# Will this change to a Trainium2 kernel pass its check?

The kernel runs 3 model parts in a row (retnet, hunyuan, clip) on the 8 cores of one Trainium2 chip. It is written with Tile and Bass and kept as a source tree under src/, which a build step joins into one file. The check builds it, runs it in the instruction-level simulator with the race detector on, and compares the outputs with a reference. The source before the change passes.

## The change

~~~diff
--- a/src/common/memory.py
+++ b/src/common/memory.py
@@ -96,7 +96,7 @@
         "cond": "4", "mod": "6055", "heads": "7", "tp": "012", "qk": "34", "vv": "56", "tq": "7", "first_max": "013501351701",
         "s": "017010101017017017", "st": "24", "pv": "6", "memT": "62", "kT": "6", "vectors": "0",
         "own": "12", "mixT": "3", "acc": "012", "cq": "01", "css": "2", "cs": "34730147", "ctp": "5", "cpv": "6", "m2T": "2",
-        "co": "017", "mean": "3", "gate": "56", "var": "4", "bup": "7", "up": "012345", "x2": "67", "dn": "012345",
+        "co": "017", "mean": "3", "gate": "67", "var": "4", "bup": "7", "up": "012345", "x2": "67", "dn": "012345",
     },
     "clip": {"t": "120", "mm": "345", "s": "67"},
 }
--- a/src/hunyuan/ffn.py
+++ b/src/hunyuan/ffn.py
@@ -5,6 +5,7 @@
 from src.common.norm import centred, feature_sum, rsqrt_ln
 from src.common.order import scoped
 from src.hunyuan.config import D, HALF, HT, KT, NT, OWN, RUN, SL
+FIRST_PIECE = 3
 HALVES = 2
 @scoped
 def centre(L):
@@ -76,12 +77,14 @@
     dst = L.hid[:, ht, 3 * hf:3 * hf + 3, :].rearrange("p i (r j) -> p r i j", r=8)
     nc.scalar.activation(dst, u[:].rearrange("p r (i j) -> p r i j", j=16), ACT.Gelu_apprx_tanh, bias=L.bup[:, ht:ht + 1])
 @scoped
-def up_first(L, meanwhile):
+def up_first(L, between, meanwhile):
     ups = [L.bank("up", [128, 8, HALF]) for _ in range(HT)]
     for kt in range(KT):
         for ht in range(HT):
             product(L.nc, ups[ht][:], [up_pair(L, 0, ht, kt)], opens=kt == 0, closes=kt == KT - 1)
-    meanwhile()
+        if kt == FIRST_PIECE - 1:
+            between(L)
+    meanwhile(L)
     for ht in range(HT):
         up_finish(L, ups[ht], 0, ht)
 @scoped
--- a/src/hunyuan/layer.py
+++ b/src/hunyuan/layer.py
@@ -10,7 +10,7 @@
     text_bias, text_copy, text_norm, text_scale, text_share, text_turn, turn_mix2,
 )
 from src.hunyuan.ffn import (
-    COLUMNS, HALVES, alloc_ffn, centre, deviation, down_columns, down_finish, down_matmul, gate_rows, hand_rows, own_gate,
+    COLUMNS, FIRST_PIECE, HALVES, alloc_ffn, centre, deviation, down_columns, down_finish, down_matmul, gate_rows, hand_rows, own_gate,
     move_gate, parts_sent, prepare_up, residual_rows, send_part, split_gate, up_first, up_second,
 )
 from src.hunyuan.loads import load_attention, load_cross, load_down, load_ffn
@@ -87,7 +87,7 @@
     load_ffn(L)
 def second_norm(L, open_next):
     centre(L)
-    for i, (k0, k1) in enumerate(((0, 3), (3, KT))):
+    for i, (k0, k1) in enumerate(((0, FIRST_PIECE), (FIRST_PIECE, KT))):
         L.block.broadcast(L.cAll[0][:, :, k0:k1, :], L.cT[:, 0, k0:k1, :], f"c{i}", repeat="R p m t -> S p R m t")
     deviation(L)
     L.block.broadcast(L.rall[:], L.rstd[:], "rall", repeat="R p t -> S p R t")
@@ -99,12 +99,13 @@
     alloc_ffn(L)
     L.warm_pe(6, 4)
     prepare_up(L)
+    up_first(L, gate, residual_rows)
+def gate(L):
     finish_mod(L, 5)
     split_gate(L)
     for g in (0, 4, 8):
         gate_rows(L, g)
     own_gate(L)
-    up_first(L, lambda: residual_rows(L))
 def open_last(L, landing, slots):
     L.recv = [L.tile("recv", [128, 8, SL], BF) for _ in range(NT)]
     L.block = L.exchange.open([*L.recv, *landing], numbered(part=NT, sent=HALVES) + slots, reads=NT, stream="last")
--- a/src/hunyuan/plan.py
+++ b/src/hunyuan/plan.py
@@ -8,7 +8,7 @@
 """
 ORDER_OUTPUT = "km0 km1 gain share f2 base w73 mix0 w71 mix1 o0 o1 o2 load"
 ORDER_CROSS = """
-cq0 bco cq1 cn0 mod3 cq2 cn1 cs0 cq3 cn2 cs1 cT0 cs2 w22 cv0 cn3 cT1 f3 cs3 w32 cv1 cT2 w22 mT0 cv2 cT3
-co0 cv3 mT1 co1 mT2 mod5 co2
+cq0 bco cq1 cn0 mod3 cq2 cn1 cs0 cq3 cn2 cs1 cT0 cs2 w22 cv0 cn3 cT1 cs3 w32 cv1 cT2 w22 mT0 cv2 cT3
+co0 cv3 mT1 co1 mT2 f3 w41 co2 mod5
 """
 
~~~

## Review

The change moves the gate work between the third and fourth k-tile of the first up product, moves gate banks from 56 to 67, and edits ORDER_CROSS. This look asks for the bank table in src/common/memory.py.

~~~text
$ cat -n src/common/memory.py | sed -n '80,150p'
80	}
81	def check(stage, names):
82	    full = {"r": "retnet", "h": "hunyuan", "c": "clip"}
83	    spans = [(*AREAS[".".join(full.get(part, part) for part in name.split("."))], name) for name in names.split()]
84	    spans.sort()
85	    for (at, size, name), (start, _, other) in zip(spans, [*spans[1:], (END, 0, "the end")]):
86	        assert at % 32 == 0 and at + size <= start, (stage, name, other)
87	for item in STAGES.items():
88	    check(*item)
89	BANKS = {
90	    "retnet": {
91	        "v_ps": "076000", "g_ps": "543226", "qk_ps": "212613", "st_ps": "27175724", "mix_ps": "045341", "mixT_ps": "534660",
92	        "o_ps": "175767", "x1_ps": "532323", "u_ps": "454545", "hidT_ps": "111113", "d_ps": "0270" + 4 * "0267" + "6734",
93	        "sum_ps": "7",
94	    },
95	    "hunyuan": {
96	        "cond": "4", "mod": "6055", "heads": "7", "tp": "012", "qk": "34", "vv": "56", "tq": "7", "first_max": "013501351701",
97	        "s": "017010101017017017", "st": "24", "pv": "6", "memT": "62", "kT": "6", "vectors": "0",
98	        "own": "12", "mixT": "3", "acc": "012", "cq": "01", "css": "2", "cs": "34730147", "ctp": "5", "cpv": "6", "m2T": "2",
99	        "co": "017", "mean": "3", "gate": "56", "var": "4", "bup": "7", "up": "012345", "x2": "67", "dn": "012345",
100	    },
101	    "clip": {"t": "120", "mm": "345", "s": "67"},
102	}
~~~

This look asks what src/hunyuan/ffn.py does in gate_rows, own_gate, split_gate and residual_rows, and which tiles and engines each line names.

~~~text
$ cat -n src/hunyuan/ffn.py | sed -n '1,80p'
1	import concourse.bass as bass
2	from src.common.handover import rows_to_dies
3	from src.common.matmul import accumulate, add_up, product, split, turn
4	from src.common.names import ACT, ALU, AX, BF, each
5	from src.common.norm import centred, feature_sum, rsqrt_ln
6	from src.common.order import scoped
7	from src.hunyuan.config import D, HALF, HT, KT, NT, OWN, RUN, SL
8	HALVES = 2
9	@scoped
10	def centre(L):
11	    nc = L.nc
12	    mean = L.bank("mean", [128, OWN])
13	    feature_sum(nc, mean[:], L.ones[:], [L.x2b[:, m, :] for m in range(KT)])
14	    for hf in range(2):
15	        ts = slice(HALF * hf, HALF * hf + HALF)
16	        centred(nc, L.cT[:, hf, :, :], mean[:, ts], L.x2T[:, :, ts], D)
17	@scoped
18	def deviation(L):
19	    nc = L.nc
20	    nc.vector.tensor_tensor(L.csq[:], L.cT[:], L.cT[:], ALU.mult)
21	    var = L.bank("var", [128, OWN])
22	    feature_sum(nc, var[:], L.ones[:], [L.csq[:, :, m, :] for m in range(KT)])
23	    rsqrt_ln(nc, L.rstd[:], var[:], 1.0 / D, L.eps)
24	def alloc_ffn(L):
25	    L.part = {}
26	    L.hid = L.tile("hid", [128, HT, NT, 128], BF)
27	    L.o = [area.tile("o", [128, SL], BF) for area in (L.areas["o_a"], L.areas["o_b"]) for _ in range(NT // 2)]
28	@scoped
29	def prepare_up(L):
30	    nc = L.nc
31	    s3, L.bup = L.tile("s3", [128, KT, 2], BF), L.tile("bup", [128, HT])
32	    split(nc, s3, L.modT[:, KT:2 * KT])
33	    bps = L.bank("bup", [128, HT, 2])
34	    for kt in range(KT):
35	        cols = [L.wup.row(kt)[:, 128 * ht:128 * ht + 128] for ht in range(HT)]
36	        accumulate(nc, [(bps[:, ht, :], w, s3[:, kt, :], ht == kt == 0, kt == KT - 1) for ht, w in enumerate(cols)])
37	        nc.vector.tensor_scalar(L.wup.row(kt), L.wup.row(kt), L.modT[:, 2 * KT + kt:2 * KT + kt + 1], None, ALU.mult)
38	    nc.vector.tensor_reduce(L.bup[:], bps[:], AX.X, ALU.add)
39	    nc.vector.tensor_tensor(L.bup[:], L.bup[:], L.vecT[:, L.vcol["b_up"]:L.vcol["b_up"] + HT], ALU.add)
40	def split_gate(L):
41	    L.gate = L.tile("gate", [128, D])
42	    L.m5 = L.tile("m5", [128, KT, 2], BF)
43	    split(L.nc, L.m5, L.modT[:, 3 * KT:4 * KT])
44	@scoped
45	def gate_rows(L, g):
46	    nc = L.nc
47	    n = min(4, KT - g)
48	    ps = L.bank("gate", [128, 4, 128])
49	    for i in range(n):
50	        product(nc, ps[:, i, :], [(L.m5[:, g + i, j:j + 1].to_broadcast([128, 128]), L.ident[:]) for j in range(2)])
51	    nc.scalar.copy(L.gate[:, 128 * g:128 * (g + n)], ps[:, 0:n, :].rearrange("p a b -> p (a b)"))
52	@scoped
53	def own_gate(L):
54	    pid = L.program.rank(L.nc.scalar)
55	    L.gsl = L.tile("gsl", [128, SL])
56	    L.nc.scalar.copy(L.gsl[:], L.gate[:, bass.ds(pid * SL, SL)])
57	@scoped
58	def residual_rows(L):
59	    nc = L.nc
60	    gb = L.tile("gb5", [128, KT])
61	    b0 = L.vcol["b_down"]
62	    nc.vector.tensor_tensor(gb[:], L.modT[:, 3 * KT:4 * KT], L.vecT[:, b0:b0 + KT], ALU.mult)
63	    xb = L.tile("xb", [128, KT, OWN], BF)
64	    nc.vector.tensor_tensor(xb[:], L.x2T[:], each(gb[:], OWN), ALU.add)
65	    for m0, m1 in ((0, 6), (6, KT)):
66	        tp = L.bank("x2", [128, 8, 128], BF)
67	        turn(nc, tp, [xb[:, m, :] for m in range(m0, m1)], L.ident)
68	        nc.scalar.copy(L.x2rows[:, 128 * m0:128 * m1], tp[0:OWN, 0:m1 - m0, :].rearrange("p a b -> p (a b)"))
69	    L.second.broadcast(L.x2tok[:], L.x2rows[:], "x2", rearrange="R (t j) (S n) -> S (R j) t n", sizes={"j": 16, "n": SL})
70	def up_pair(L, hf, ht, kt):
71	    return L.wup.row(kt)[:, 128 * ht:128 * ht + 128], L.cAll[hf][:, :, kt, :]
72	def up_finish(L, up, hf, ht):
73	    nc = L.nc
74	    u = L.scratch("u3", [128, 8, HALF])
75	    nc.vector.tensor_tensor(u[:], up[:], L.rall[:, :, HALF * hf:HALF * hf + HALF], ALU.mult)
76	    dst = L.hid[:, ht, 3 * hf:3 * hf + 3, :].rearrange("p i (r j) -> p r i j", r=8)
77	    nc.scalar.activation(dst, u[:].rearrange("p r (i j) -> p r i j", j=16), ACT.Gelu_apprx_tanh, bias=L.bup[:, ht:ht + 1])
78	@scoped
79	def up_first(L, meanwhile):
80	    ups = [L.bank("up", [128, 8, HALF]) for _ in range(HT)]
~~~

The bank table gives mod "6055", up "012345", gate "56" before the change, bup "7", x2 "67". up_first takes six up banks before between(L) runs finish_mod(L, 5). This look asks where layer.py opens and finishes the mod groups.

~~~text
$ cat -n src/hunyuan/layer.py | sed -n '1,75p'
1	from src.common.exchange import numbered
2	from src.common.handover import own_rows
3	from src.common.names import ACT, BF
4	from src.common.order import known_at_end, run_words
5	from src.common.planner import Cost, act, mm
6	from src.hunyuan.attn import alloc_attention, alloc_mix, exp_scores, first_max, max_row, score_max, share_mix, weigh_values
7	from src.hunyuan.config import D, E, H, HALF, HT, KT, M_TXT, NT, OWN, RUN, SL
8	from src.hunyuan.cross import (
9	    add_b_co, alloc_cross, co_part, cq_group, cq_norm, cross_scores, cross_turn, cross_values, text_gain, text_kv,
10	    text_bias, text_copy, text_norm, text_scale, text_share, text_turn, turn_mix2,
11	)
12	from src.hunyuan.ffn import (
13	    COLUMNS, HALVES, alloc_ffn, centre, deviation, down_columns, down_finish, down_matmul, gate_rows, hand_rows, own_gate,
14	    move_gate, parts_sent, prepare_up, residual_rows, send_part, split_gate, up_first, up_second,
15	)
16	from src.hunyuan.loads import load_attention, load_cross, load_down, load_ffn
17	from src.hunyuan.mod import LATE, finish_mod, part_mod2, share_late, share_mod2
18	from src.hunyuan.oproj import o_group, residual_base, turn_mix
19	from src.hunyuan.plan import ORDER_ATTENTION, ORDER_CROSS, ORDER_HEADS, ORDER_OUTPUT
20	from src.hunyuan.qkv import (
21	    alloc_qkv_phase, ln_apply, ln_stats, qk_bias, qk_norm, qk_rms, qk_turn, qkv_matmul, turn_tiles, v_bias, v_matmul,
22	)
23	from src.hunyuan.vectors import setup_constants, turn_head_vectors, turn_vectors
24	STEPS = {
25	    "t": turn_tiles, "s": ln_stats, "a": ln_apply, "q": qkv_matmul, "v": v_matmul, "z": qk_bias, "b": v_bias, "n": qk_rms,
26	    "m": qk_norm, "k": qk_turn, "h": turn_head_vectors,
27	    "own": lambda L: own_tokens(L), "part": lambda L, _: part_mod2(L), "mod": lambda L, i: share_mod2(L) if i == 2 else share_late(L, i), "e": first_max,
28	    "E": exp_scores, "V": weigh_values, "M": score_max, "R": max_row, "X": share_mix,
29	    "w": lambda L, bank, n: L.warm_pe(bank, n), "memT": text_turn, "memC": text_copy,
30	    "kv": text_kv, "kz": text_bias, "kn": text_norm, "km": text_scale, "vec": turn_vectors, "f": finish_mod, "base": residual_base, "mix": turn_mix,
31	    "gain": text_gain, "share": text_share,
32	    "o": lambda L, i: o_group(L, 4 * i),
33	    "cq": cq_group, "bco": add_b_co, "cn": cq_norm, "cs": cross_scores, "cT": cross_turn, "cv": cross_values,
34	    "load": load_cross, "sg": split_gate, "mT": turn_mix2, "co": co_part,
35	}
36	def early_exchanges(L):
37	    L.m2 = L.tile("m2", [128, 8, KT])
38	    return [L.m2], ["m2", "m2_read"]
39	def open_first(L):
40	    L.late = {i: L.tile(f"late{i}", [128, 8, n * KT]) for i, n in LATE.items()}
41	    L.Kall = L.tile("Kall", [128, 8, 2, M_TXT], BF)
42	    L.Vall = L.tile("Vall", [128, 8, 2, 2, E + 1], BF)
43	    L.mixg = [L.tile(f"mixg{hf}", [HALF, 8, SL], BF) for hf in range(2)]
44	    L.own = L.tile("own", [OWN, D], BF)
45	    landing = [*L.late.values(), L.Kall, L.Vall, *L.mixg, L.own]
46	    L.block = L.first = L.exchange.open(landing, ["m3", "m5", "own", "k", "v", "mix0", "mix1"], reads=1, stream="ffn")
47	def own_tokens(L):
48	    own_rows(L.block, L.own[:], L.x, "own", RUN)
49	    L.block.release("own")
50	def prepare(L):
51	    alloc_qkv_phase(L)
52	    setup_constants(L)
53	def heads(L, more):
54	    alloc_attention(L)
55	    run_words(L, ORDER_HEADS, STEPS | more)
56	def attention(L):
57	    nc = L.nc
58	    L.kc = L.tile("kc", [128, 2, M_TXT], BF)
59	    L.vc = L.tile("vc", [128, 2, 2, E + 1], BF)
60	    nc.gpsimd.memset(L.vc[:, :, :, E:E + 1], 1.0)
61	    nc.gpsimd.memset(L.kc[64:128, :, :], 0.0)
62	    L.xpT = L.tile("xpT", [128, KT, OWN])
63	    L.x1T = L.tile("x1T", [128, KT, OWN])
64	    L.x1b = L.tile("x1b", [128, KT, OWN], BF)
65	    L.mixT = L.tile("mixT", [128, KT, OWN], BF)
66	    alloc_mix(L)
67	    load_attention(L)
68	    with nc.named_scope("self_attention"):
69	        run_words(L, ORDER_ATTENTION, STEPS)
70	def output(L):
71	    L.nc.scalar.preload_act_table_set("natural_log_exp_and_others")
72	    run_words(L, ORDER_OUTPUT, STEPS)
73	def open_second(L):
74	    L.rstd = L.tile("rstd", [128, OWN])
75	    L.qc = L.tile("qc", [E, H, OWN], BF)
~~~

The up and mod strings both hold bank 5, so a mod tile finished after the up tiles open is a possible cycle of waits. This look asks where finish_mod is defined, and which lines of src/ mention mod groups or ask for the mod bank.

~~~text
$ grep -rnE 'finish_mod|start_mod|open_mod|"mod"|mod_group|mod[0-9]|modT|\.mod\b' src
src/hunyuan/config.py:27:    "hrows": "early", "m01": "m01", "mod01": "m01", "m2": "m2", "own": "own", "memx": "memx", "memT": "memT", "w_ck": "w_ck", "w_cv": "w_cv",
src/hunyuan/config.py:42:PLACED = "w_o_a w_o_b w_mod01 w_mod2 w_mod345 w_qkv w_cq w_co_a w_co_b w_up w_down o_a o_b"
src/hunyuan/layer.py:17:from src.hunyuan.mod import LATE, finish_mod, part_mod2, share_late, share_mod2
src/hunyuan/layer.py:27:    "own": lambda L: own_tokens(L), "part": lambda L, _: part_mod2(L), "mod": lambda L, i: share_mod2(L) if i == 2 else share_late(L, i), "e": first_max,
src/hunyuan/layer.py:30:    "kv": text_kv, "kz": text_bias, "kn": text_norm, "km": text_scale, "vec": turn_vectors, "f": finish_mod, "base": residual_base, "mix": turn_mix,
src/hunyuan/layer.py:102:    finish_mod(L, 5)
src/hunyuan/plan.py:2:D t01 s2 a2 q0 Y4 s3 z0 n0 a3 q1 Y5 stores t23 z1 n1 h q2 k0 s4 part2 mod2 z2 n2 a4 q3 t4 k1 s5 z3 a5 q4 k2 n3 open z4 t5 n4
src/hunyuan/plan.py:11:cq0 bco cq1 cn0 mod3 cq2 cn1 cs0 cq3 cn2 cs1 cT0 cs2 w22 cv0 cn3 cT1 f3 cs3 w32 cv1 cT2 w22 mT0 cv2 cT3
src/hunyuan/plan.py:12:co0 cv3 mT1 co1 mT2 mod5 co2
src/hunyuan/vectors.py:11:    L.modT = L.tile("modT", [128, 66])
src/hunyuan/mod.py:25:    ps = L.bank("mod", [128, len(pieces) * n, 2])
src/hunyuan/mod.py:43:def mod01_tiles(L):
src/hunyuan/mod.py:46:    L.mod01 = L.tile("mod01", [128, 2 * KT])
src/hunyuan/mod.py:47:def matmuls_mod01(L):
src/hunyuan/mod.py:49:def share_mod01(L, block, matmuls):
src/hunyuan/mod.py:53:def finish_mod01(L):
src/hunyuan/mod.py:54:    mod_finish(L, L.m01[:], L.mod01[:], L.b01[:].rearrange("p i t -> p (i t)"))
src/hunyuan/mod.py:55:    L.nc.vector.tensor_scalar(L.mod01[:, KT:], L.mod01[:, KT:], 1.0, None, ALU.add)
src/hunyuan/mod.py:56:def part_mod2(L):
src/hunyuan/mod.py:59:def share_mod2(L):
src/hunyuan/mod.py:61:def mod2_sent(L):
src/hunyuan/mod.py:68:def finish_mod(L, i):
src/hunyuan/mod.py:70:    mod_finish(L, L.m2[:] if i == 2 else L.late[i][:], L.modT[:, at], L.vecT[:, at])
src/hunyuan/ffn.py:32:    split(nc, s3, L.modT[:, KT:2 * KT])
src/hunyuan/ffn.py:37:        nc.vector.tensor_scalar(L.wup.row(kt), L.wup.row(kt), L.modT[:, 2 * KT + kt:2 * KT + kt + 1], None, ALU.mult)
src/hunyuan/ffn.py:43:    split(L.nc, L.m5, L.modT[:, 3 * KT:4 * KT])
src/hunyuan/ffn.py:62:    nc.vector.tensor_tensor(gb[:], L.modT[:, 3 * KT:4 * KT], L.vecT[:, b0:b0 + KT], ALU.mult)
src/hunyuan/loads.py:32:def plan_mod01(L):
src/hunyuan/loads.py:33:    L.wm01, plan = plan_wmod(L, "mod01_", 0, 22 * 128, L.areas["w_mod01"], pieces=2)
src/hunyuan/loads.py:37:    L.stream.load("hunyuan", [cond, *plan_mod01(L), *vectors], seen=arrived)
src/hunyuan/loads.py:61:def load_mod2(L, seen):
src/hunyuan/loads.py:62:    L.wm2, plan = plan_wmod(L, "mod2_", 22 * 128, 11 * 128, L.areas["w_mod2"])
src/hunyuan/loads.py:70:    L.wm[3], mod = plan_wmod(L, "mod3_", 33 * 128, 22 * 128, L.areas["w_mod345"], pieces=2)
src/hunyuan/loads.py:75:    L.wm[5], mod = plan_wmod(L, "mod5_", 55 * 128, 11 * 128, L.areas["w_mod345"])
src/hunyuan/qkv.py:32:            sc, sh = L.mod01[:, KT + kt:KT + kt + 1], L.mod01[:, kt:kt + 1]
src/hunyuan/oproj.py:9:    nc.vector.tensor_tensor(L.gb[:], L.modT[:, 0:KT], L.vecT[:, L.vcol["b_o"]:L.vcol["b_o"] + KT], ALU.mult)
src/hunyuan/oproj.py:34:    nc.vector.tensor_tensor(u[:, 0:n, :], acc[:, 0:n, :], each(L.modT[:, g:g + n], OWN), ALU.mult)
src/schedule.py:13:from src.hunyuan.mod import finish_mod01, matmuls_mod01, mod01_tiles, mod2_sent, natural_log, share_mod01, silu_cond
src/schedule.py:33:    mod01_tiles(h)
src/schedule.py:44:    r.beside = matmuls_mod01(h)
(53 lines in all)
~~~

The bank strings are read one digit per request, likely in order. This look asks where bank() and BANKS are defined in src/.

~~~text
$ grep -rnE 'BANKS|def bank|def scoped|def tile|def scratch|def warm_pe|def pick|parse_order|ORDER_CROSS' src
src/main.py:10:def tile_stack_retnet_hunyuan_clip_b_kernel(tc, ins, outs):
src/hunyuan/config.py:47:    def warm_pe(self, bank, n):
src/hunyuan/layer.py:19:from src.hunyuan.plan import ORDER_ATTENTION, ORDER_CROSS, ORDER_HEADS, ORDER_OUTPUT
src/hunyuan/layer.py:86:    run_words(L, ORDER_CROSS, STEPS)
src/hunyuan/plan.py:10:ORDER_CROSS = """
src/common/arena.py:1:from src.common.memory import AREAS, BANKS, END
src/common/arena.py:18:    def bank(self, name, shape, dtype, b):
src/common/arena.py:23:        self.arena, self.plan = arena, BANKS[layer]
src/common/arena.py:53:    def tile(self, name, shape, dtype, at=None):
src/common/order.py:22:def scoped(fn):
src/common/memory.py:89:BANKS = {
src/common/program.py:41:    def tile(self, name, shape, dtype=F32):
src/common/program.py:47:    def scratch(self, name, shape, dtype=F32):
src/clip/config.py:94:def tile_groups(n, count=MT):
~~~

mod.py line 25 takes the mod bank in the part that computes a share, and line 70 in finish_mod reads L.late[i], no bank seen there yet. This look asks what share_late and finish_mod do with modT ranges and exchanges.

~~~text
$ cat -n src/hunyuan/mod.py | sed -n '1,75p'
1	from src.common.matmul import accumulate, product, split
2	from src.common.names import ACT, ALU, AX, BF
3	from src.common.order import scoped
4	from src.hunyuan.config import D, KT, SL
5	COLS = [slice(128 * j, 128 * j + 128) for j in range(KT)]
6	@scoped
7	def silu_cond(L):
8	    nc = L.nc
9	    c = L.bank("cond", [128, 2])
10	    product(nc, c[:, 0:1], [(L.cond[0:1, 0:128], L.ones[0:1, 0:1])])
11	    product(nc, c[0:48, 1:2], [(L.cond[0:1, 128:SL], L.ones[0:1, 0:1])])
12	    t = L.tile("silt", [128, 2])
13	    L.sil = L.tile("sil", [128, 2, 2], BF)
14	    nc.vector.memset(t[:], 0.0)
15	    nc.scalar.activation(t[:, 0:1], c[:, 0:1], ACT.Tanh, scale=0.5)
16	    nc.scalar.activation(t[0:48, 1:2], c[0:48, 1:2], ACT.Tanh, scale=0.5)
17	    nc.vector.tensor_scalar(t[:], t[:], 0.5, 0.5, ALU.mult, ALU.add)
18	    nc.vector.tensor_tensor(t[:, 0:1], t[:, 0:1], c[:, 0:1], ALU.mult)
19	    nc.vector.tensor_tensor(t[0:48, 1:2], t[0:48, 1:2], c[0:48, 1:2], ALU.mult)
20	    split(nc, L.sil, t[:])
21	def natural_log(L):
22	    L.nc.scalar.preload_act_table_set("natural_log_exp_and_others")
23	def mod_matmuls(L, pieces, cols, part, at_once=None):
24	    nc, n = L.nc, len(cols)
25	    ps = L.bank("mod", [128, len(pieces) * n, 2])
26	    for k, rows in ((0, 128), (1, 48)):
27	        slots = [(ps[:, i * n + j, :], w[k][:, c], L.sil[0:rows, k, :], i + j + k == 0, k == 1)
28	                 for i, w in enumerate(pieces) for j, c in enumerate(cols)]
29	        step = at_once if at_once and k == 0 else len(slots)
30	        for at in range(0, len(slots), step):
31	            accumulate(nc, slots[at:at + step])
32	            if step < len(slots):
33	                yield
34	    nc.vector.tensor_reduce(part, ps[:], AX.X, ALU.add)
35	@scoped
36	def mod_matvec(L, pieces, cols, part):
37	    for _ in mod_matmuls(L, pieces, cols, part):
38	        pass
39	def mod_finish(L, every, dst, bias):
40	    nc = L.nc
41	    nc.vector.tensor_reduce(dst, every.rearrange("p r t -> p t r"), AX.X, ALU.add)
42	    nc.vector.tensor_tensor(dst, dst, bias, ALU.add)
43	def mod01_tiles(L):
44	    L.m01 = L.tile("m01", [128, 8, 2 * KT])
45	    L.part01 = L.tile("part01", [128, 2 * KT])
46	    L.mod01 = L.tile("mod01", [128, 2 * KT])
47	def matmuls_mod01(L):
48	    return mod_matmuls(L, L.wm01, [slice(t, D, KT) for t in range(KT)], L.part01[:], at_once=2)
49	def share_mod01(L, block, matmuls):
50	    for _ in matmuls:
51	        pass
52	    block.broadcast(L.m01[:], L.part01[:], "m01", repeat="R p t -> S p R t")
53	def finish_mod01(L):
54	    mod_finish(L, L.m01[:], L.mod01[:], L.b01[:].rearrange("p i t -> p (i t)"))
55	    L.nc.vector.tensor_scalar(L.mod01[:, KT:], L.mod01[:, KT:], 1.0, None, ALU.add)
56	def part_mod2(L):
57	    L.part2 = L.tile("part2", [128, KT])
58	    mod_matvec(L, L.wm2, COLS, L.part2[:])
59	def share_mod2(L):
60	    L.rows_block.broadcast(L.m2[:], L.part2[:], "m2", read="m2_read", repeat="R p t -> S p R t")
61	def mod2_sent(L):
62	    L.rows_block.wait_reads("m2_read", 1, [L.part2])
63	LATE = {3: 2, 5: 1}
64	def share_late(L, i):
65	    part = L.tile(f"part{i}", [128, LATE[i] * KT])
66	    mod_matvec(L, L.wm[i], COLS, part[:])
67	    L.first.broadcast(L.late[i][:], part[:], f"m{i}", repeat="R p t -> S p R t")
68	def finish_mod(L, i):
69	    at = slice((i - 2) * KT, (i - 2 + LATE.get(i, 1)) * KT)
70	    mod_finish(L, L.m2[:] if i == 2 else L.late[i][:], L.modT[:, at], L.vecT[:, at])
~~~

layer.py lines 39 to 46 give the first exchange slots m3, m5, own, k, v, mix0 and mix1 with reads=1. This look asks what follows in open_second, cross, second_norm and the rest of the feed-forward order.

~~~text
$ cat -n src/hunyuan/layer.py | sed -n '73,150p'
73	def open_second(L):
74	    L.rstd = L.tile("rstd", [128, OWN])
75	    L.qc = L.tile("qc", [E, H, OWN], BF)
76	    L.cT = L.tile("cT", [128, 2, KT, HALF], BF)
77	    L.x2rows = L.tile("x2rows", [OWN, D], BF)
78	    L.rall = L.tile("rall", [128, 8, OWN])
79	    L.x2tok = L.tile("x2tok", [128, NT, SL], BF)
80	    L.cAll = [L.tile("cAll", [128, 8, KT, HALF], BF) for _ in range(2)]
81	    L.block = L.exchange.open([*L.cAll, L.rall, L.x2tok], numbered(c=3) + ["rall", "x2"])
82	def cross(L):
83	    open_second(L)
84	    L.x2T = L.xpT
85	    alloc_cross(L)
86	    run_words(L, ORDER_CROSS, STEPS)
87	    load_ffn(L)
88	def second_norm(L, open_next):
89	    centre(L)
90	    for i, (k0, k1) in enumerate(((0, 3), (3, KT))):
91	        L.block.broadcast(L.cAll[0][:, :, k0:k1, :], L.cT[:, 0, k0:k1, :], f"c{i}", repeat="R p m t -> S p R m t")
92	    deviation(L)
93	    L.block.broadcast(L.rall[:], L.rstd[:], "rall", repeat="R p t -> S p R t")
94	    L.block.broadcast(L.cAll[1][:], L.cT[:, 1, :, :], "c2", repeat="R p m t -> S p R m t")
95	    load_down(L)
96	    L.second = L.block
97	    open_next()
98	    L.nc.scalar.preload_act_table(ACT.Gelu_apprx_tanh)
99	    alloc_ffn(L)
100	    L.warm_pe(6, 4)
101	    prepare_up(L)
102	    finish_mod(L, 5)
103	    split_gate(L)
104	    for g in (0, 4, 8):
105	        gate_rows(L, g)
106	    own_gate(L)
107	    up_first(L, lambda: residual_rows(L))
108	def open_last(L, landing, slots):
109	    L.recv = [L.tile("recv", [128, 8, SL], BF) for _ in range(NT)]
110	    L.block = L.exchange.open([*L.recv, *landing], numbered(part=NT, sent=HALVES) + slots, reads=NT, stream="last")
111	LAST = 3
112	RANKS = {3: -2, 4: 2.5, 5: 5}
113	def down(L, tokens, meanwhile):
114	    for tt in range(NT - LAST):
115	        down_matmul(L, tt)
116	    known_at_end(L.nc, L.recv[0:NT - LAST])
117	    for ht in range(HT):
118	        if ht % 2 == 0:
119	            finish_tile(L, ht // 2, tokens)
120	        up_second(L, ht)
121	    L.nc.scalar.preload_act_table_set("exp_and_others")
122	    move_gate(L)
123	    meanwhile()
124	    parts_sent(L, 0)
125	def finish_tile(L, tt, tokens, bank=None):
126	    down_finish(L, tt, bank)
127	    hand_rows(L, tt, tokens.get(tt))
128	def last_products(L, bank):
129	    for tt in range(NT - LAST, NT):
130	        for columns in COLUMNS:
131	            n = columns[1] - columns[0]
132	            last = {"sets": ("last_product",)} if (tt, columns) == (NT - 1, COLUMNS[-1]) else {}
133	            yield Cost(("pe", mm(n, HT)), ("act", act(n)), bank="mm", rank=RANKS[tt], **last)
134	            down_columns(L, tt, columns, bank("mm", [128, 512]))
135	        yield Cost(("pool", 0.2), join=True, sets=("part", tt), lag=6.0, rank=0)
136	        send_part(L, tt)
137	def last_sums(L, tokens, arrivals, latency, bank):
138	    for tt in range(NT - LAST, NT):
139	        event = {"sets": arrivals[tt], "lag": latency} if tt in arrivals else {}
140	        yield Cost(("pe", 0.8), ("dve", 0.8), bank="t", needs=[("part", tt)], rank=0, **event)
141	        finish_tile(L, tt, tokens, bank("t", [128, SL]))
142	    parts_sent(L, 1)
~~~

arena.py line 18 defines bank. This look asks how a digit of the plan is consumed.

~~~text
$ cat -n src/common/arena.py | sed -n '1,75p'
1	from src.common.memory import AREAS, BANKS, END
2	from src.common.names import F32
3	BANK = 2048
4	def size_of(shape, dtype):
5	    size = 4 if dtype == F32 else 2
6	    for n in shape[1:]:
7	        size *= n
8	    return -(-size // 32) * 32
9	class Arena:
10	    def __init__(self, tc, stack):
11	        self.sbuf = stack.enter_context(tc.sbuf_pool(name="arena", bufs=1))
12	        self.psum = stack.enter_context(tc.psum_pool(name="banks", bufs=1))
13	        self.serial = 0
14	    def at(self, name, shape, dtype, offset):
15	        assert offset + size_of(shape, dtype) <= END, name
16	        self.serial += 1
17	        return self.sbuf.tile(shape, dtype, name=f"{name}_{self.serial}", offset=offset)
18	    def bank(self, name, shape, dtype, b):
19	        self.serial += 1
20	        return self.psum.tile(shape, dtype, name=f"{name}_{self.serial}", offset=BANK * b)
21	class Banks:
22	    def __init__(self, arena, layer):
23	        self.arena, self.plan = arena, BANKS[layer]
24	        self.taken = dict.fromkeys(self.plan, 0)
25	    def __call__(self, name, shape, dtype=F32):
26	        k, self.taken[name] = self.taken[name], self.taken[name] + 1
27	        return self.arena.bank(name, shape, dtype, int(self.plan[name][k % len(self.plan[name])]))
28	class GivenBanks(Banks):
29	    given = ()
30	    def __call__(self, name, shape, dtype=F32):
31	        b, *self.given = self.given
32	        assert str(b) in self.plan[name], name
33	        return self.arena.bank(name, shape, dtype, b)
34	class Ring:
35	    def __init__(self, arena, name, first, size, n, shape, dtype):
36	        self.arena, self.name, self.first, self.size, self.n = arena, name, first, size, n
37	        self.shape, self.dtype, self.turn = shape, dtype, 0
38	    def next(self, shape=None, dtype=None):
39	        shape, dtype = shape or self.shape, dtype or self.dtype
40	        assert size_of(shape, dtype) <= self.size, self.name
41	        k, self.turn = self.turn, (self.turn + 1) % self.n
42	        return self.arena.at(self.name, shape, dtype, self.first + k * self.size)
43	class Area:
44	    def __init__(self, arena, name):
45	        self.arena, self.name = arena, name
46	        self.start, self.size = AREAS[name]
47	        self.used, self.rings = 0, {}
48	    def take(self, name, size, at=None):
49	        if at is None:
50	            at, self.used = self.used, self.used + size
51	        assert at + size <= self.size, (self.name, name, at, size, self.size)
52	        return self.start + at
53	    def tile(self, name, shape, dtype, at=None):
54	        return self.arena.at(name, shape, dtype, self.take(name, size_of(shape, dtype), at))
55	    def ring(self, name, shape, dtype, n, at=None, room=None):
56	        size = room or size_of(shape, dtype)
57	        return Ring(self.arena, name, self.take(name, n * size, at), size, n, shape, dtype)
58	    def turn(self, name, shape, dtype, n=2, room=None):
59	        if name not in self.rings:
60	            self.rings[name] = self.ring(name, shape, dtype, n, room=room)
61	        return self.rings[name].next(shape, dtype)
~~~

Lines 21 to 27 of arena.py take the k-th digit in request order; mod requests finish inside mod_matmuls, not in finish_mod, which only uses DVE. This look asks how exchange.py opens and settles slots such as m3 and m5.

~~~text
$ cat -n src/common/exchange.py | sed -n '1,75p'
1	from contextlib import ExitStack
2	from src.common.arms import ARMS, Me, popcount
3	from src.common.names import CHIP, CORES, ENG
4	def numbered(**counts):
5	    return [f"{name}{i}" for name, n in counts.items() for i in range(n)]
6	class Exchange:
7	    RING = 44
8	    def __init__(self, tc):
9	        self.tc, self.block, self.unsettled = tc, None, []
10	    def open_first(self, landing, slot):
11	        return self.open(landing, numbered(unused=self.RING - 1) + [slot])
12	    def open(self, landing, slots, reads=0, settle=True, **how):
13	        self.close(settle)
14	        stack = ExitStack()
15	        assert len(slots) + reads <= self.RING, "the ring is too small"
16	        landing = [t[:] for t in landing]
17	        cc = stack.enter_context(self.tc.collective(replica_groups=CHIP, shared_outs=landing, sems=len(slots) + reads, **how))
18	        self.block = Block(self.tc, cc, stack, slots)
19	        return self.block
20	    def close(self, settle=True):
21	        if self.block is not None:
22	            self.unsettled.append(self.block)
23	            if settle:
24	                self.settle()
25	            self.block.stack.close()
26	            self.block = None
27	    def settle(self):
28	        for block in self.unsettled:
29	            block.settle(0)
30	        self.unsettled = []
31	class Block:
32	    def __init__(self, tc, cc, stack, slots):
33	        self.tc, self.cc, self.stack = tc, cc, stack
34	        self.slot = dict(zip(slots, cc.sems))
35	        self.reads = list(cc.sems[len(slots):])
36	        self.reading = []
37	    def broadcast(self, dst, src, slot, read=None, **pattern):
38	        cc, pattern = self.cc, pattern or {"repeat": "R p f -> S p R f"}
39	        local = None if read is None else self.slot[read]
40	        inc = cc.remote_dma_broadcast_einops(dst, src, remote_sem=self.slot[slot], local_sem=local, **pattern)
41	        cc.wait_inc(self.slot[slot], inc, acquire=[dst])
42	        return cc.last_trigger
43	    def wait_reads(self, slot, count, sources):
44	        inc = count * self.tc.nc.gpsimd.remote_dma_broadcast_local_sem_inc
45	        self.cc.wait_inc(self.slot[slot], inc, acquire_for_writing=[t[:] for t in sources], block_collective=True)
46	    def send(self, slot, build, mask, sources, landing, increments, receivers=range(CORES)):
47	        self.settle(len(self.reads) - 1)
48	        arrived, read = self.slot[slot], self.reads[0]
49	        self.reads.append(self.reads.pop(0))
50	        for arm in self.tc.SwitchCoreId([ENG.Pool], n=ARMS):
51	            me = Me(arm, arrived)
52	            self.cc.remote_dma_fused(build(me), local_sem=read)
53	            if len(receivers) < CORES and me.core in receivers:
54	                self.cc.wait_inc(arrived, increments, acquire=landing)
55	        self.reading.append((slot, read, popcount(mask), sources))
56	        if len(receivers) == CORES:
57	            self.cc.wait_inc(arrived, increments, acquire=landing)
58	    def settle(self, left):
59	        while len(self.reading) > left:
60	            _, read, count, sources = self.reading.pop(0)
61	            self.cc.wait_inc(read, count, acquire_for_writing=sources, block_collective=True)
62	    def release(self, slot):
63	        while any(pending[0] == slot for pending in self.reading):
64	            self.settle(len(self.reading) - 1)
~~~

This look asks whether co_part in src/hunyuan/cross.py reads modT columns that the delayed f3 writes, and what tiles it opens.

~~~text
$ cat -n src/hunyuan/cross.py | sed -n '122,150p'
122	@scoped
123	def co_part(L, part):
124	    k0, k1 = PARTS[part]
125	    if part == 0:
126	        L.co = [L.bank("co", [128, 4, OWN]) for _ in range(3)]
127	    for g in range(0, KT, 4):
128	        n = min(4, KT - g)
129	        slots = []
130	        for mm in range(n):
131	            for kt in range(k0, k1):
132	                w = L.wco.row(kt)[:, 128 * (g + mm):128 * (g + mm) + 128]
133	                slots.append((L.co[g // 4][:, mm, :], w, L.mix2T[:, kt, :], mm == 0 and kt == 0, kt == KT - 1))
134	        accumulate(L.nc, slots)
135	        if k1 == KT:
136	            co_finish(L, L.co[g // 4], g, n)
137	def co_finish(L, acc, g, n):
138	    nc = L.nc
139	    nc.vector.tensor_tensor(L.x2T[:, g:g + n, :], acc[:, 0:n, :], L.x1T[:, g:g + n, :], ALU.add)
140	    nc.scalar.copy(L.x2b[:, g:g + n, :], L.x2T[:, g:g + n, :])
~~~

cross.py lines 122 to 140 read no modT. Up sums in banks 0 to 5 stay open while gate products run in banks 6 and 7. This look asks how product and accumulate in src/common/matmul.py set the opening and closing flags.

~~~text
$ grep -rnE . src/common/matmul.py
1:from src.common.names import ALU
2:def product(nc, out, pairs, opens=True, closes=True, beside=(), **how):
3:    pairs = list(pairs)
4:    for i, (lhsT, rhs) in enumerate(pairs):
5:        first, last = opens and i == 0, closes and i == len(pairs) - 1
6:        done = nc.tensor.matmul(out, lhsT, rhs, start=first, stop=last, **how)
7:        next(iter(beside), None)
8:    return done
9:def accumulate(nc, slots):
10:    for out, lhsT, rhs, opens, last in slots:
11:        done = nc.tensor.matmul(out, lhsT, rhs, start=opens, stop=last, skip_group_check=True)
12:    return done
13:def warm(nc, bank, stationary, moving, n):
14:    for _ in range(n):
15:        nc.tensor.matmul(bank, stationary, moving, start=True, stop=True)
16:def turn(nc, out, pieces, ident):
17:    for i, src in enumerate(pieces):
18:        rows, cols = src.shape
19:        last = nc.tensor.transpose(out[0:cols, i, 0:rows], src, ident[0:rows, 0:rows])
20:    return last
21:def add_up(nc, out, ident, parts, **how):
22:    return product(nc, out, [(ident[:], part) for part in parts], **how)
23:def split(nc, parts, src):
24:    high, low = parts[:, :, 0], parts[:, :, 1]
25:    nc.vector.tensor_copy(high, src)
26:    nc.vector.tensor_tensor(low, src, high, ALU.subtract)
~~~

Through matmul.py, up_first sets start only on kt 0 and stop only on the last kt of each up sum; each gate product opens and closes its own sum. second_norm takes an open_next that has not been shown. This look asks what src/schedule.py traces around second_norm and down.

~~~text
$ cat -n src/schedule.py | sed -n '58,100p'
58	        retnet.feed_forward(r, down)
59	    natural_log(h)
60	    for b in (0, 1, 2):
61	        store_rows(r, b)
62	    def last_product(_):
63	        retnet.feed_forward(r, "D5")
64	    def last_rows(_, b):
65	        retnet.feed_forward(r, f"Y{b}")
66	    def last_stores(_):
67	        hunyuan_loads.load_mod2(h, r.recv[5])
68	        for b in (3, 4, 5):
69	            store_rows(r, b)
70	    def open_first(_):
71	        parts_sent(r)
72	        rows_sent(r)
73	        mod2_sent(h)
74	        hunyuan.open_first(h)
75	    hunyuan.heads(h, {"D": last_product, "Y": last_rows, "stores": last_stores, "open": open_first})
76	def hunyuan_to_clip(h, c):
77	    left = LeftOver(h.program, h.out)
78	    tokens = clip.token_tiles(c, hunyuan.D)
79	    def open_last():
80	        landing, slots = clip.early_exchanges(c)
81	        landing += [*c.tokens.values(), left.rows]
82	        hunyuan.open_last(h, landing, [f"rows{t}" for t in tokens] + slots + [left.slot])
83	        c.first_block = h.block
84	    hunyuan.second_norm(h, open_last)
85	    left.mine = [o[:] for o in h.o]
86	    clip_loads.prefetch(c)
87	    known_at_end(h.nc, [h.rall, h.x2tok, h.cAll[1]])
88	    def first_chunk():
89	        clip.prepare(c)
90	        spread_first_vectors(c)
91	        for _ in first_norm_rows(c, CHUNKS[0]):
92	            pass
93	    hunyuan.down(h, tokens, first_chunk)
94	    products = hunyuan.last_products(h, c.bank)
95	    sums = hunyuan.last_sums(h, tokens, {3: ("rows", "b"), 4: ("rows", "c")}, 7.0, c.bank)
96	    clip.both_layers(c, {("rows", "a"): 2.0}, products, sums, left)
~~~

schedule.py lines 76 to 93 trace open_last inside second_norm, ahead of the gate in both versions. Does the changed kernel pass?

## Verdict

1. The gate work moves from before up_first to after its third k-tile; its banks become 6 and 7; f3 and mod5 move later in ORDER_CROSS, and w41 is added.
2. Banks: six up tiles hold 0 to 5 (memory.py 99) while the gate runs. gate_rows now takes 6, 7, 6 (arena.py 25-27). finish_mod takes no bank (mod.py 39-42, 68-70); mod bank 5 belongs to mod_matmuls, reduced at line 34 and traced in cross. bup is reduced (ffn.py 38) before the gate. So no slot cycle; leaving "56" would likely have made one.
3. PSUM sums: start and stop are set only at the ends of each up sum (up_first in the diff, matmul.py 6); the gate products lie in other banks.
4. f3 writes modT columns 11 to 32. Their readers are ffn.py 32 and 37, traced after cross. co_part reads none (cross.py 122-140).
5. m5: its send still precedes open_last, and its wait is still declared inside cross (exchange.py 41). The m5 send is traced before that of c0, so the wait between k-tiles likely closes no loop.
6. SBUF: s3, bup, gate, m5, gsl, gb5, xb keep their allocation order, so offsets hold.
7. w41 warms bank 4 after cs3 and before var.
8. Open: the scheduler's own order was not read. The step 5 risk weighs most and likely comes out safe.

Forecast: passes.

## The check

~~~text
tile_stack_retnet_hunyuan_clip_b.py: 50 modules, 3135 lines
Relative error of output 0 in the simulator: 4.580e-03
Relative error of output 1 in the simulator: 5.366e-03
Relative error of output 2 in the simulator: 6.734e-03
1 passed
~~~

## What the pass rests on

The changed kernel passed with three small relative errors. This look at 02-tile.md asks what Tile does when a gate tile opens over an up bank whose sum is unfinished.

~~~text
$ cat -n docs/trainium-docs/programming-models/02-tile.md | sed -n '44,54p'
(library or docs, not printed)
~~~

Line 48 says of tiles placed by offset that the first write of one is held back until those written earlier on the same bytes are no longer used, so a gate on bank 5 would likely wait for up_finish. This look asks whether the scheduler may put traced-later PE work ahead of it.

~~~text
$ grep -rnE '[Ss]cheduler.*(reorder|order|priority|trace|ready)|program order|trace order|out of order' docs/trainium-docs/programming-models/02-tile.md
(library or docs, not printed)
~~~

This look asks which lines of tile.py describe a deadlock over tile slots.

~~~text
$ grep -rnE 'reorder|deadlock(ed)? waiting|priority|traced (later|earlier|before)|released? (before|early)|overlapping tile' lib/concourse/tile.py
(library or docs, not printed)
~~~

02-tile.md line 110 says that Tile keeps dependencies, not the traced order: in the default scheduler's simulation, an engine with nothing to do gets whichever of its ready instructions ranks first in priority, usually the one traced first. But src/schedule.py traces this kernel inside `manual_schedule()`, so PE keeps the written order: a gate on bank 5 would hold back the later up products that up_finish needs, and "56" would deadlock. The grep of tile.py showed no line on slot deadlocks. This try asks instead what happens when the up sums do not stay open across the gate.

up_first now pauses six PSUM sums after k-tile FIRST_PIECE - 1 while gate products run. The pause is harmless to the sums because the product call in up_first (src/hunyuan/ffn.py) sets start at kt 0 and stop at kt KT - 1 alone, so k-tiles 3 to 10 add to what 0 to 2 left in banks 0 to 5. Closing each sum at the pause and opening it again at kt 3 overwrites the first three k-tiles. The patch edits no wait and moves no bank, so nothing should stall or race, and the comparison should fail with wrong values.

~~~diff
--- a/src/hunyuan/ffn.py
+++ b/src/hunyuan/ffn.py
@@ -81,7 +81,7 @@
     ups = [L.bank("up", [128, 8, HALF]) for _ in range(HT)]
     for kt in range(KT):
         for ht in range(HT):
-            product(L.nc, ups[ht][:], [up_pair(L, 0, ht, kt)], opens=kt == 0, closes=kt == KT - 1)
+            product(L.nc, ups[ht][:], [up_pair(L, 0, ht, kt)], opens=kt in (0, FIRST_PIECE), closes=kt in (FIRST_PIECE - 1, KT - 1))
         if kt == FIRST_PIECE - 1:
             between(L)
     meanwhile(L)
~~~

Wrong values are likely: the build and the run should finish without a race or a deadlock, output 0 likely stays at 4.580e-03, and output 1, likely output 2 as well, should exceed the tolerance against the reference.

~~~text
tile_stack_retnet_hunyuan_clip_b.py: 50 modules, 3135 lines
Relative error of output 0 in the simulator: 4.580e-03
Relative error of output 1 in the simulator: 5.233e-02
Relative error of output 2 in the simulator: 6.979e-02
E   AssertionError: relative error 5.232956e-02 > 2e-2 in output 1
E   assert 0.05232956223075555 < 0.02
1 failed
~~~

## Why

In src/hunyuan/ffn.py, up_first traces the gate work after k-tile 2 of six up sums in banks 0 to 5; gate_rows takes banks 6, 7 and 6. Each sum sets start at kt 0 and stop at kt KT - 1, so k-tiles 3 to 10 add to the first three. The changed kernel passed; with each sum closed at kt 2 and opened again at kt 3, output 1 failed at 5.233e-02 against 2e-2. The runs do not isolate the gate's banks, the later f3 and mod5, or w41, and none reopened the sums without the gate between. In these runs, up sums opened at kt 0 and closed at kt KT - 1 passed with the gate rows between their k-tiles, and sums reopened at kt 3 failed.

Read before the verdict: src/common/memory.py:80-150, src/hunyuan/ffn.py:1-80, src/hunyuan/layer.py:1-75, src/hunyuan/mod.py:1-75, src/hunyuan/layer.py:73-150, src/common/arena.py:1-75, src/common/exchange.py:1-75, src/hunyuan/cross.py:122-150, src/schedule.py:58-100.
